# Will this change to a Trainium2 kernel pass its check?

The kernel runs 3 model parts in a row (opt350, modernb, gemma1b) on the 8 cores of one Trainium2 chip. It is written with Tile and Bass and kept as a source tree under src/, which a build step joins into one file. The check builds it, runs it in the instruction-level simulator with the race detector on, and compares the outputs with a reference. The source before the change passes.

## The change

~~~diff
--- a/src/common/exchange.py
+++ b/src/common/exchange.py
@@ -1,9 +1,17 @@
 from src.common.base import GROUPS
-_count = [0]
-def broadcast(tc, out, in_, *, gather=None, scatter=None, sizes=None):
-    _count[0] += 1
-    with tc.collective(replica_groups=GROUPS, shared_outs=[out], sems=1, stream=f"x{_count[0]}") as cc:
-        (recv,) = cc.sems
-        inc = cc.remote_dma_broadcast_einops(out, in_, remote_sem=recv, repeat=gather, rearrange=scatter, sizes=sizes)
-        cc.wait_inc(recv, inc, acquire=[out])
+class Exchange:
+    def __init__(self, ctx, names, outs):
+        self.tc, self.names, self.sent = ctx.tc, names, {}
+        self.outs = outs
+    def open(self, stack):
+        outs = [out for out in self.outs]
+        self.cc = stack.enter_context(self.tc.collective(replica_groups=GROUPS, shared_outs=outs, sems=len(self.names)))
+        self.sems = dict(zip(self.names, self.cc.sems))
+    def send(self, name, out, in_, *, gather=None, scatter=None, sizes=None):
+        inc = self.cc.remote_dma_broadcast_einops(out, in_, remote_sem=self.sems[name], repeat=gather, rearrange=scatter, sizes=sizes)
+        total, outs = self.sent.get(name, (0, []))
+        self.sent[name] = (total + inc, outs + [out])
+    def arrive(self, name):
+        total, outs = self.sent.pop(name)
+        self.cc.wait_inc(self.sems[name], total, acquire=outs)
 
--- a/src/common/lanes.py
+++ b/src/common/lanes.py
@@ -7,7 +7,7 @@
 class At:
     time: float
 FLIGHT = 6.0
-FLIGHT_MAIN = 10.0
+FLIGHT_MAIN = 8.0
 HOP = 0.12
 def columns(ap):
     n = 1
--- a/src/gemma1b/ffn.py
+++ b/src/gemma1b/ffn.py
@@ -1,5 +1,4 @@
 from src.common.base import ALU, BF16
-from src.common.exchange import broadcast
 from src.common.gelu import gelu_times
 from src.common.lanes import FREE, SENT
 from src.gemma1b.config import FC, FT, KC
@@ -9,7 +8,8 @@
     stat = ctx.arena("g_mixS")
     ctx.nc.real.gpsimd.memset(stat[:], 0.0)
     ctx.g["y"] = zero_bank(ctx)
-    broadcast(ctx.tc, mixR[:].rearrange("p r k b -> p r (k b)"), mixT[:].rearrange("p j c b -> p (j c b)"), gather="R p f -> S p R f")
+    ctx.exchange.send("g_mix", mixR[:].rearrange("p r k b -> p r (k b)"), mixT[:].rearrange("p j c b -> p (j c b)"), gather="R p f -> S p R f")
+    ctx.exchange.arrive("g_mix")
     yield SENT
 def project(ctx):
     yield ctx.stream.need("g_wo")
--- a/src/gemma1b/finish.py
+++ b/src/gemma1b/finish.py
@@ -1,11 +1,11 @@
 from src.common.base import ALU
-from src.common.exchange import broadcast
 from src.common.lanes import SENT
 from src.common.pe import accumulate
 from src.gemma1b.config import SPLIT, WIDE
 from src.gemma1b.tiled import row_rstd
 def gather(ctx):
-    broadcast(ctx.tc, ctx.arena("g_parts")[:], ctx.arena("g_part")[:], gather="R p f -> S p R f")
+    ctx.exchange.send("g_parts", ctx.arena("g_parts")[:], ctx.arena("g_part")[:], gather="R p f -> S p R f")
+    ctx.exchange.arrive("g_parts")
     yield SENT
 def finish(ctx):
     nc, A = ctx.nc, ctx.arena
--- a/src/gemma1b/plan.py
+++ b/src/gemma1b/plan.py
@@ -33,7 +33,7 @@
     Buf("g_vn", (1, SEQ, HD), BF16, "g_qkv", "g_mix"),
     Buf("g_pT", (128, 9, 128), BF16, "g_mix", "g_mix"),
     Buf("g_m", (64, HD), BF16, "g_mix", "g_mix"),
-    Buf("g_mixR", (128, 8, 8, 2), BF16, "g_qkv", "g_proj"),
+    Buf("g_mixR", (128, 8, 8, 2), BF16, "g_scores", "g_proj"),
     Buf("g_mixS", (128, 8, 32), BF16, "g_swap", "g_proj"),
     Buf("g_t", (128, WIDE), F32, "g_proj", "g_out"),
     Buf("g_gelu", (128, 2, FT), F32, "g_up", "g_up"),
@@ -41,6 +41,6 @@
     Buf("g_hidT", (FC, 2, 128), BF16, "g_up", "g_down"),
     Buf("g_part", (128, WIDE), BF16, "g_down", "g_out"),
     Buf("g_y", (128, WIDE), BF16, "g_out", "g_out"),
-    Buf("g_parts", (128, 8, WIDE), BF16, "g_proj", "g_out"),
+    Buf("g_parts", (128, 8, WIDE), BF16, "g_scores", "g_out"),
 ]
 
--- a/src/modernb/attention.py
+++ b/src/modernb/attention.py
@@ -7,13 +7,14 @@
     for j in range(3):
         head = 4 * j + h
         for c in range(chunks):
-            lhsT, rhs = v[:keys, c, head * HD : (head + 1) * HD], pt[:keys, c, 32 * j : 32 * j + 32]
+            cols = slice(head * HD, (head + 1) * HD)
+            lhsT, rhs = v[0][:keys, cols] if c == 0 else v[1][:keys, c - 1, cols], pt[:keys, c, 32 * j : 32 * j + 32]
             ctx.nc.tensor.matmul(out=mix[rows, head // 2], lhsT=lhsT, rhs=rhs, start=c == 0, stop=c == chunks - 1, tile_position=(0, rows.start))
 def attend(ctx, sets):
     nc, A, ident = ctx.nc, ctx.arena, ctx.consts.ident
     k0 = A("m_all0")[:].rearrange("p r (w h j t) -> p w h j r t", w=2, h=HH, j=3)[:, 1]
     k1 = A("m_all1")[:].rearrange("p r (h j u t) -> p h j u r t", h=HH, j=3, u=2)
-    v, parts = A("m_vall"), [slice(32 * j, 32 * j + 32) for j in range(3)]
+    v, parts = (A("m_vall0"), A("m_vall1")), [slice(32 * j, 32 * j + 32) for j in range(3)]
     units = [(s, h) for s in sets for h in range(HH)]
     p, pt, mix = {}, {}, {}
     def first(u):
@@ -83,7 +84,7 @@
     yield
     mix = A.bank([128, KC, 32])
     for h in range(HH):
-        values(ctx, mix, h, FAST_KEYS, A("m_vall")[:, 0:1], pt[:, h : h + 1], 1)
+        values(ctx, mix, h, FAST_KEYS, [A("m_vall0")], pt[:, h : h + 1], 1)
     yield
     nc.vector.tensor_copy(out=A("m_mixTf")[:], in_=mix[:])
     yield
--- a/src/modernb/finish.py
+++ b/src/modernb/finish.py
@@ -1,13 +1,17 @@
 from src.common.base import BF16
-from src.common.exchange import broadcast
-def publish(ctx, s):
-    nc = ctx.nc
-    whole = nc.dram_tensor(f"y1_all{s.name}", [8 * 96, 256], BF16)
-    broadcast(ctx.tc, whole[:, :], ctx.arena(f"m_y{s.name}")[:], gather="R p c -> S (R p) c")
-    first = 0 if s.block == 0 else 128
-    out = ctx.outs[1][first : first + 8 * s.own, :].rearrange("(s t) (j c) -> j s t c", s=8, j=3)
-    src = whole[:, :].rearrange("(s j t) c -> j s t c", s=8, j=3)
-    for j in range(3):
-        nc.sync.dma_start(out=out[j], in_=src[j, :, : s.own])
+from src.modernb.config import SETS
+def y1_buffers(ctx):
+    return [ctx.nc.dram_tensor(f"y1_all{s.name}", [8 * 96, 256], BF16) for s in SETS[:2]]
+def send_y1(ctx, s):
+    ctx.exchange.send("y1", ctx.y1[s.block][:, :], ctx.arena(f"m_y{s.name}")[:], gather="R p c -> S (R p) c")
+    yield
+def store_y1(ctx):
+    ctx.exchange.arrive("y1")
+    for s in SETS[:2]:
+        first = 0 if s.block == 0 else 128
+        out = ctx.outs[1][first : first + 8 * s.own, :].rearrange("(s t) (j c) -> j s t c", s=8, j=3)
+        src = ctx.y1[s.block][:, :].rearrange("(s j t) c -> j s t c", s=8, j=3)
+        for j in range(3):
+            ctx.nc.sync.dma_start(out=out[j], in_=src[j, :, : s.own])
     yield
 
--- a/src/modernb/keys.py
+++ b/src/modernb/keys.py
@@ -1,4 +1,3 @@
-from src.common.exchange import broadcast
 from src.common.lanes import FREE, SENT
 def pick_fast(ctx):
     nc, A, y, pick = ctx.nc, ctx.arena, ctx.arena("o_y0"), ctx.m["pick"]["fast"]
@@ -11,14 +10,18 @@
     yield FREE
 def exchange0(ctx):
     A = ctx.arena
-    broadcast(ctx.tc, A("m_all0")[:], A("m_send0")[:].rearrange("p w h j t -> p (w h j t)"), gather="R p f -> S p R f")
-    broadcast(ctx.tc, A("m_vall")[:, 0], A("m_v0")[:], gather="R t c -> S (R t) c")
-    broadcast(ctx.tc, A("m_yall")[:], A("m_ysend")[:], gather="R v c -> S (R v) c")
+    send = ctx.exchange.send
+    send("m_keys0", A("m_all0")[:], A("m_send0")[:].rearrange("p w h j t -> p (w h j t)"), gather="R p f -> S p R f")
+    send("m_keys0", A("m_vall0")[:], A("m_v0")[:], gather="R t c -> S (R t) c")
+    send("m_keys0", A("m_yall")[:], A("m_ysend")[:], gather="R v c -> S (R v) c")
+    ctx.exchange.arrive("m_keys0")
     yield SENT
 def exchange1(ctx):
     A = ctx.arena
-    broadcast(ctx.tc, A("m_all1")[:], A("m_send1")[:, 1].rearrange("p h j t -> p (h j t)"), gather="R p f -> S p R f")
+    send = ctx.exchange.send
+    send("m_keys1", A("m_all1")[:], A("m_send1")[:, 1].rearrange("p h j t -> p (h j t)"), gather="R p f -> S p R f")
     for h in range(2):
-        broadcast(ctx.tc, A("m_vall")[:, 1 + h], A("m_v1")[16 * h : 16 * h + 16], gather="R t c -> S (R t) c")
+        send("m_keys1", A("m_vall1")[:, h], A("m_v1")[16 * h : 16 * h + 16], gather="R t c -> S (R t) c")
+    ctx.exchange.arrive("m_keys1")
     yield SENT
 
--- a/src/modernb/plan.py
+++ b/src/modernb/plan.py
@@ -10,13 +10,14 @@
     Buf("m_wdown", (128, F // 128, D), BF16, "m_load_f", "m_ffn1"),
     Buf("m_send0", (64, 2, HH, 3, 16), BF16, "m_qkv0", "m_keys0"),
     Buf("m_send1", (64, 2, HH, 3, 32), BF16, "m_qkv1", "m_keys1"),
-    Buf("m_all0", (64, 8, 2 * HH * 3 * 16), BF16, "o_ffn0", "m_attn1"),
-    Buf("m_all1", (64, 8, HH * 3 * 32), BF16, "m_keys1", "m_attn1"),
+    Buf("m_all0", (64, 8, 2 * HH * 3 * 16), BF16, "o_qkv0", "m_attn1"),
+    Buf("m_all1", (64, 8, HH * 3 * 32), BF16, "g_scores", "m_attn1"),
     Buf("m_v0", (16, D), BF16, "m_qkv0", "m_keys0"),
     Buf("m_v1", (32, D), BF16, "m_qkv1", "m_keys1"),
-    Buf("m_vall", (128, 3, D), BF16, "o_ffn0", "m_attn1"),
+    Buf("m_vall0", (128, D), BF16, "o_qkv0", "m_attn1"),
+    Buf("m_vall1", (128, 2, D), BF16, "g_scores", "m_attn1"),
     Buf("m_ysend", (8, D), BF16, "m_qkv0", "m_keys0"),
-    Buf("m_yall", (64, D), BF16, "o_ffn0", "m_projf"),
+    Buf("m_yall", (64, D), BF16, "o_qkv0", "m_projf"),
     Buf("m_e", (96, 2, T), BF16, "m_attn1", "m_attn1"),
     Buf("m_p", (96, 3, T), BF16, "m_attn1", "m_attn1"),
     Buf("m_pt", (128, 3, 3, 96), BF16, "m_attn1", "m_attn1"),
--- a/src/opt350/ffn.py
+++ b/src/opt350/ffn.py
@@ -1,5 +1,4 @@
 from src.common.base import ACT, ALU
-from src.common.exchange import broadcast
 from src.common.lanes import FREE, SENT
 from src.common.pe import accumulate_steps, copy
 from src.opt350.config import FM, KC
@@ -30,6 +29,7 @@
     yield
 def scatter_parts(ctx, b):
     out, in_ = ctx.arena(f"o_partR{b.i}")[:], ctx.arena(f"o_part{b.i}")[:]
-    broadcast(ctx.tc, out, in_, scatter="R (S r) g c -> S (R r) g c", sizes=dict(S=8))
+    ctx.exchange.send(f"o_part{b.i}", out, in_, scatter="R (S r) g c -> S (R r) g c", sizes=dict(S=8))
+    ctx.exchange.arrive(f"o_part{b.i}")
     yield SENT
 
--- a/src/opt350/finish.py
+++ b/src/opt350/finish.py
@@ -1,7 +1,6 @@
 from src.common.base import ALU, BF16
-from src.common.exchange import broadcast
 from src.common.tiled import accumulate_tiled, row_stats
-from src.opt350.config import EPS
+from src.opt350.config import BLOCKS, EPS
 from src.opt350.load import row_step, spread
 from src.opt350.proj import same
 def finish(ctx, b):
@@ -21,13 +20,18 @@
 def gains(ctx, b):
     spread(ctx, b, "g_m", "b_m")
     yield
-def publish(ctx, b):
-    nc, rows = ctx.nc, b.rows
-    whole = nc.dram_tensor(f"y0_all{b.i}", [8 * 128, rows.width], BF16)
-    broadcast(ctx.tc, whole[:, :], ctx.arena(f"o_y{b.i}")[:], gather="R p c -> S (R p) c")
-    out = ctx.outs[0][b.cols, :].rearrange("(s t) (j c) -> s j t c", s=8, j=rows.ranges)
-    src = whole[:, :].rearrange("(s j t) c -> s j t c", s=8, j=rows.ranges)
-    for j in range(rows.ranges):
-        nc.sync.dma_start(out=out[:, j], in_=src[:, j])
+def send_y0(ctx, b):
+    ctx.exchange.send("y0", ctx.y0[b.i][:, :], ctx.arena(f"o_y{b.i}")[:], gather="R p c -> S (R p) c")
+    yield
+def y0_buffers(ctx):
+    return [ctx.nc.dram_tensor(f"y0_all{b.i}", [8 * 128, b.rows.width], BF16) for b in BLOCKS]
+def store_y0(ctx):
+    ctx.exchange.arrive("y0")
+    for b in BLOCKS:
+        rows = b.rows
+        out = ctx.outs[0][b.cols, :].rearrange("(s t) (j c) -> s j t c", s=8, j=rows.ranges)
+        src = ctx.y0[b.i][:, :].rearrange("(s j t) c -> s j t c", s=8, j=rows.ranges)
+        for j in range(rows.ranges):
+            ctx.nc.sync.dma_start(out=out[:, j], in_=src[:, j])
     yield
 
--- a/src/opt350/load.py
+++ b/src/opt350/load.py
@@ -29,11 +29,11 @@
         src = x[bass.ds(ctx.consts.pid, 1), j].rearrange("o t c -> (o t) c")
         parts.append((ctx.arena(f"o_xown{b.i}")[rows.part(j)], src))
     ctx.stream.load(f"o_xown{b.i}", parts)
-def queue(ctx):
-    A, ins, later = ctx.arena, ctx.ins, ctx.stream.later
-    later("o_wo", lambda: matrix(A("o_wo")[:], ins["opt350_w_o"][:, :]))
-    later("o_wup", lambda: matrix(A("o_wup")[:].rearrange("p k m c -> p k (m c)"), ins["opt350_w_up"][:, :]))
-    later("o_wdown", lambda: matrix(A("o_wdown")[:], ins["opt350_w_down"][:, :]))
+def load_weights(ctx):
+    A, ins, load = ctx.arena, ctx.ins, ctx.stream.load
+    load("o_wo", matrix(A("o_wo")[:], ins["opt350_w_o"][:, :]))
+    load("o_wup", matrix(A("o_wup")[:].rearrange("p k m c -> p k (m c)"), ins["opt350_w_up"][:, :]))
+    load("o_wdown", matrix(A("o_wdown")[:], ins["opt350_w_down"][:, :]))
 def row_step(ctx, b, name):
     pick, rows = ctx.consts.row_pick[: len(ROWS), ROWS.index(name), : b.own], ctx.arena("o_rows")
     return lambda j: (pick, rows[:, b.rows.cols(j)])
--- a/src/opt350/plan.py
+++ b/src/opt350/plan.py
@@ -35,16 +35,16 @@
     i, w = b.i, b.rows.width
     BUFS += [
         Buf(f"o_xown{i}", (128, w), BF16, "o_load", f"o_proj{i}"),
-        Buf(f"o_mixR{i}", (128, 8, b.own), BF16, ("o_load", "o_attn1")[i], f"o_proj{i}"),
+        Buf(f"o_mixR{i}", (128, 8, b.own), BF16, "o_qkv0", f"o_proj{i}"),
         Buf(f"o_hat{i}", (128, w), BF16, f"o_proj{i}", f"o_gather{i}"),
         Buf(f"o_x1Tg{i}", (128, KC, b.own), BF16, f"o_proj{i}", f"o_proj{i}"),
         Buf(f"o_x1T{i}", (128, KC, b.own), BF16, f"o_proj{i}", f"o_gather{i}"),
-        Buf(f"o_x1R{i}", (128, 8, KC, b.own), BF16, ("o_load", "o_attn1")[i], f"o_ffn{i}"),
+        Buf(f"o_x1R{i}", (128, 8, KC, b.own), BF16, "o_qkv0", f"o_ffn{i}"),
         Buf(f"o_x1g{i}", (128, w), BF16, f"o_gather{i}", f"o_gather{i}"),
         Buf(f"o_x1{i}", (128, w), BF16, f"o_gather{i}", f"o_sum{i}"),
         Buf(f"o_hT{i}", (128, FM, b.n), BF16, f"o_ffn{i}", f"o_ffn{i}"),
         Buf(f"o_part{i}", (128, b.groups, D), BF16, f"o_ffn{i}", f"o_ffn{i}"),
-        Buf(f"o_partR{i}", (128, b.groups, D), BF16, f"o_ffn{i}", f"o_sum{i}", over=f"o_x1R{i}"),
+        Buf(f"o_partR{i}", (128, b.groups, D), BF16, "o_qkv0", f"o_sum{i}"),
         Buf(f"o_fin{i}", (128, w), F32, f"o_sum{i}", f"o_sum{i}"),
         Buf(f"o_y{i}", (128, w), BF16, f"o_sum{i}", "m_proj1"),
         Buf(f"o_g_a{i}", (128, w), BF16, "o_attn0", f"o_gather{i}"),
--- a/src/opt350/proj.py
+++ b/src/opt350/proj.py
@@ -1,12 +1,12 @@
 from src.common.base import ALU
-from src.common.exchange import broadcast
 from src.common.lanes import SENT
 from src.common.tiled import accumulate_tiled, normalize, row_stats, transpose_rows
 from src.opt350.config import EPS, KC
 from src.opt350.load import row_step
 def exchange_mix(ctx, b):
     out, in_ = ctx.arena(f"o_mixR{b.i}")[:], ctx.arena("o_mixT")[:, b.cols]
-    broadcast(ctx.tc, out, in_, scatter="R p (S t) -> S p R t", sizes=dict(S=8))
+    ctx.exchange.send(f"o_mix{b.i}", out, in_, scatter="R p (S t) -> S p R t", sizes=dict(S=8))
+    ctx.exchange.arrive(f"o_mix{b.i}")
     yield SENT
 def same(ctx, b):
     return ctx.consts.same32 if b.own == 32 else ctx.consts.same64
@@ -34,7 +34,8 @@
     nc.vector.tensor_tensor(out=view(x1T), in0=view(t), in1=cols("opt350_b_a"), op=ALU.add)
     yield
 def gather_x1(ctx, b):
-    broadcast(ctx.tc, ctx.arena(f"o_x1R{b.i}")[:], ctx.arena(f"o_x1T{b.i}")[:], gather="R p k t -> S p R k t")
+    ctx.exchange.send(f"o_x1{b.i}", ctx.arena(f"o_x1R{b.i}")[:], ctx.arena(f"o_x1T{b.i}")[:], gather="R p k t -> S p R k t")
+    ctx.exchange.arrive(f"o_x1{b.i}")
     keep_x1(ctx, b)
     yield SENT
 def keep_x1(ctx, b):
--- a/src/schedule.py
+++ b/src/schedule.py
@@ -1,6 +1,8 @@
+from contextlib import ExitStack
 from types import SimpleNamespace
 from src.common.arena import Arena
 from src.common.consts import Consts
+from src.common.exchange import Exchange
 from src.common.lanes import FREE, Lanes, Meter, ordered
 from src.common.stream import Stream
 from src.common.vectors import Columns
@@ -28,10 +30,10 @@
     ("", "", "o_qkv0 o_attn0"),
     ("m_load_a", "o_mix0 gains o_proj0 o_gather0", "o_qkv1 tables o_attn1"),
     ("m_load_f", "o_ffn0 o_sum0", "o_attn1b o_mix1"),
-    ("g_load_k", "m_norm0 m_qkv0 m_keys0", "o_proj1 o_gather1"),
+    ("", "m_norm0 m_qkv0 m_keys0", "o_proj1 o_gather1"),
     ("g_load_w", "m_attnf m_projf m_ffnf g_in", "o_ffn1"),
-    ("g_load_v", "g_qkv", "g_keys o_sum1 m_norm1 m_qkv1"),
-    ("g_load_o g_load_u", "g_scores g_mix g_swap", "m_keys1"),
+    ("g_load_k", "g_qkv", "g_keys o_sum1 m_norm1 m_qkv1"),
+    ("g_load_v g_load_o g_load_u", "g_scores g_mix g_swap", "m_keys1"),
     ("g_load_d", "g_proj", "m_attn1"),
     ("", "g_up g_down g_out", "m_proj0 m_ffn0"),
     ("", "", "m_proj1 m_ffn1 m_out"),
@@ -56,7 +58,7 @@
         "m_qkv0": lambda: [m_qkv.qkv(ctx, SET0), m_keys.pick_fast(ctx)],
         "m_keys0": lambda: [m_keys.exchange0(ctx)],
         "o_proj1": lambda: [proj.project(ctx, B1)],
-        "o_gather1": lambda: [proj.gather_x1(ctx, B1), finish.publish(ctx, B0)],
+        "o_gather1": lambda: [proj.gather_x1(ctx, B1), finish.send_y0(ctx, B0)],
         "m_attnf": lambda: [m_attention.attend_fast(ctx)],
         "m_projf": lambda: [m_ffn.project(ctx, FAST)],
         "m_ffnf": lambda: [m_ffn.ffn(ctx, FAST)],
@@ -68,8 +70,8 @@
         "g_mix": lambda: [g_attention.mix(ctx)],
         "g_swap": lambda: [g_ffn.exchange_mix(ctx)],
         "o_sum1": lambda: [finish.gains(ctx, B1), finish.finish(ctx, B1)],
-        "m_norm1": lambda: [finish.publish(ctx, B1), m_qkv.norm(ctx, SET1)],
-        "m_qkv1": lambda: [m_qkv.qkv(ctx, SET1)],
+        "m_norm1": lambda: [m_qkv.norm(ctx, SET1)],
+        "m_qkv1": lambda: [m_qkv.qkv(ctx, SET1), finish.send_y0(ctx, B1), finish.store_y0(ctx)],
         "m_keys1": lambda: [m_keys.exchange1(ctx)],
         "g_proj": lambda: [g_ffn.project(ctx)],
         "g_up": lambda: [g_ffn.up(ctx)],
@@ -77,11 +79,20 @@
         "g_out": lambda: [g_finish.finish(ctx)],
         "m_attn1": lambda: [m_attention.attend(ctx, (SET0, SET1))],
         "m_proj0": lambda: [m_ffn.project(ctx, SET0)],
-        "m_ffn0": lambda: [m_ffn.ffn(ctx, SET0)],
+        "m_ffn0": lambda: [m_ffn.ffn(ctx, SET0), m_finish.send_y1(ctx, SET0)],
         "m_proj1": lambda: [m_ffn.project(ctx, SET1)],
         "m_ffn1": lambda: [m_ffn.ffn(ctx, SET1)],
-        "m_out": lambda: [m_finish.publish(ctx, SET0), m_finish.publish(ctx, SET1)],
+        "m_out": lambda: [m_finish.send_y1(ctx, SET1), m_finish.store_y1(ctx)],
     }
+def opt_exchanges(ctx):
+    A, ctx.y0 = ctx.arena, finish.y0_buffers(ctx)
+    outs = [A(f"o_{n}{b.i}")[:] for n in ("mixR", "x1R", "partR") for b in BLOCKS] + [A("m_all0")[:], A("m_vall0")[:], A("m_yall")[:]]
+    return Exchange(ctx, ["o_mix0", "o_x10", "o_part0", "m_keys0", "o_mix1", "o_x11", "o_part1", "y0"], outs + [y[:, :] for y in ctx.y0])
+def last_exchanges(ctx):
+    A, ctx.y1 = ctx.arena, m_finish.y1_buffers(ctx)
+    outs = [A(n)[:] for n in ("m_all1", "m_vall1", "g_mixR", "g_parts")] + [y[:, :] for y in ctx.y1]
+    return Exchange(ctx, ["g_mix", "m_keys1", "g_parts", "y1"], outs)
+FIRST_OF = {1: opt_exchanges, 7: last_exchanges}
 def first_loads(ctx):
     ctx.consts = Consts(ctx)
     load.load_x(ctx)
@@ -90,13 +101,13 @@
     load.load_rest_of_x(ctx)
     load.load_rows(ctx)
     g_load.load_vectors(ctx)
+    load.load_weights(ctx)
     ctx.consts.core_number()
     for b in BLOCKS:
         load.load_own(ctx, b)
     m_tables.load_rope(ctx)
     m_tables.picks(ctx)
     m_tables.gaps(ctx)
-    load.queue(ctx)
     m_load.queue(ctx)
     g_load.queue(ctx)
 def turn_columns(ctx):
@@ -108,11 +119,15 @@
     ctx = SimpleNamespace(tc=tc, nc=Meter(tc.nc), ins=ins, outs=outs, arena=arena, m={})
     ctx.stream, lanes = Stream(ctx), Lanes(ctx)
     make = stages(ctx)
-    with ordered(tc):
+    with ordered(tc), ExitStack() as exchange_stack:
         for phase, (_, fast, main) in enumerate(PHASES):
             arena.now, arena.lane = phase, "main"
             if phase == 0:
                 first_loads(ctx)
+            if phase in FIRST_OF:
+                exchange_stack.close()
+                ctx.exchange = FIRST_OF[phase](ctx)
+                ctx.exchange.open(exchange_stack)
             lanes.run([(n, whole(make[n])) for n in fast.split()], [(n, whole(make[n])) for n in main.split()])
 def whole(make):
     for gen in make():
~~~

## Review

The diff changes PHASES in src/schedule.py by moving g_load_k and g_load_v later, and opens one collective at phase 1 and one at phase 7 over many Buf tiles. Which stages run in which phase before the change?

~~~text
$ cat -n src/schedule.py | sed -n '1,80p'
1	from types import SimpleNamespace
2	from src.common.arena import Arena
3	from src.common.consts import Consts
4	from src.common.lanes import FREE, Lanes, Meter, ordered
5	from src.common.stream import Stream
6	from src.common.vectors import Columns
7	from src.gemma1b import attention as g_attention
8	from src.gemma1b import ffn as g_ffn
9	from src.gemma1b import finish as g_finish
10	from src.gemma1b import load as g_load
11	from src.gemma1b import plan as g_plan
12	from src.gemma1b import qkv as g_qkv
13	from src.modernb import attention as m_attention
14	from src.modernb import ffn as m_ffn
15	from src.modernb import finish as m_finish
16	from src.modernb import keys as m_keys
17	from src.modernb import load as m_load
18	from src.modernb import plan as m_plan
19	from src.modernb import qkv as m_qkv
20	from src.modernb import tables as m_tables
21	from src.modernb.config import FAST, SET0, SET1
22	from src.opt350 import attention, ffn, finish, load, proj, qkv
23	from src.opt350 import plan as opt_plan
24	from src.opt350.config import BLOCKS
25	B0, B1 = BLOCKS
26	PHASES = [
27	    ("o_load", "", ""),
28	    ("", "", "o_qkv0 o_attn0"),
29	    ("m_load_a", "o_mix0 gains o_proj0 o_gather0", "o_qkv1 tables o_attn1"),
30	    ("m_load_f", "o_ffn0 o_sum0", "o_attn1b o_mix1"),
31	    ("g_load_k", "m_norm0 m_qkv0 m_keys0", "o_proj1 o_gather1"),
32	    ("g_load_w", "m_attnf m_projf m_ffnf g_in", "o_ffn1"),
33	    ("g_load_v", "g_qkv", "g_keys o_sum1 m_norm1 m_qkv1"),
34	    ("g_load_o g_load_u", "g_scores g_mix g_swap", "m_keys1"),
35	    ("g_load_d", "g_proj", "m_attn1"),
36	    ("", "g_up g_down g_out", "m_proj0 m_ffn0"),
37	    ("", "", "m_proj1 m_ffn1 m_out"),
38	]
39	PHASE_OF = {name: i for i, row in enumerate(PHASES) for names in row for name in names.split()}
40	def stages(ctx):
41	    return {
42	        "o_qkv0": lambda: [ctx.consts.products(), qkv.transpose_x(ctx, B0), turn_columns(ctx), qkv.qkv(ctx, B0)],
43	        "o_attn0": lambda: [attention.attend(ctx, B0.tiles)],
44	        "o_mix0": lambda: [proj.exchange_mix(ctx, B0)],
45	        "gains": lambda: [load.early_gains(ctx)],
46	        "tables": lambda: [m_tables.tables(ctx), g_load.constants(ctx)],
47	        "o_qkv1": lambda: [qkv.transpose_x(ctx, B1), qkv.qkv(ctx, B1)],
48	        "o_proj0": lambda: [proj.project(ctx, B0)],
49	        "o_gather0": lambda: [proj.gather_x1(ctx, B0)],
50	        "o_ffn0": lambda: [ffn.up(ctx, B0), ffn.down(ctx, B0), ffn.scatter_parts(ctx, B0)],
51	        "o_attn1": lambda: [attention.attend(ctx, B1.tiles[:2])],
52	        "o_attn1b": lambda: [attention.attend(ctx, B1.tiles[2:])],
53	        "o_sum0": lambda: [finish.gains(ctx, B0), finish.finish(ctx, B0)],
54	        "o_mix1": lambda: [proj.exchange_mix(ctx, B1)],
55	        "m_norm0": lambda: [m_qkv.norm(ctx, SET0)],
56	        "m_qkv0": lambda: [m_qkv.qkv(ctx, SET0), m_keys.pick_fast(ctx)],
57	        "m_keys0": lambda: [m_keys.exchange0(ctx)],
58	        "o_proj1": lambda: [proj.project(ctx, B1)],
59	        "o_gather1": lambda: [proj.gather_x1(ctx, B1), finish.publish(ctx, B0)],
60	        "m_attnf": lambda: [m_attention.attend_fast(ctx)],
61	        "m_projf": lambda: [m_ffn.project(ctx, FAST)],
62	        "m_ffnf": lambda: [m_ffn.ffn(ctx, FAST)],
63	        "g_in": lambda: [g_qkv.take_input(ctx)],
64	        "g_keys": lambda: [g_load.transpose_keys(ctx)],
65	        "g_qkv": lambda: [g_qkv.qkv(ctx)],
66	        "o_ffn1": lambda: [ffn.up(ctx, B1), ffn.down(ctx, B1), ffn.scatter_parts(ctx, B1)],
67	        "g_scores": lambda: [g_attention.scores(ctx), g_attention.softmax(ctx)],
68	        "g_mix": lambda: [g_attention.mix(ctx)],
69	        "g_swap": lambda: [g_ffn.exchange_mix(ctx)],
70	        "o_sum1": lambda: [finish.gains(ctx, B1), finish.finish(ctx, B1)],
71	        "m_norm1": lambda: [finish.publish(ctx, B1), m_qkv.norm(ctx, SET1)],
72	        "m_qkv1": lambda: [m_qkv.qkv(ctx, SET1)],
73	        "m_keys1": lambda: [m_keys.exchange1(ctx)],
74	        "g_proj": lambda: [g_ffn.project(ctx)],
75	        "g_up": lambda: [g_ffn.up(ctx)],
76	        "g_down": lambda: [g_ffn.down(ctx), g_finish.gather(ctx)],
77	        "g_out": lambda: [g_finish.finish(ctx)],
78	        "m_attn1": lambda: [m_attention.attend(ctx, (SET0, SET1))],
79	        "m_proj0": lambda: [m_ffn.project(ctx, SET0)],
80	        "m_ffn0": lambda: [m_ffn.ffn(ctx, SET0)],
~~~

These lines list the load names and stages of each phase; the lines that set arena.now lie past line 80. The first exchange opens at phase 1 with o_partR0 now live from o_qkv0. Where are arena, Buf, later, need and ordered defined across src, and where is over used?

~~~text
$ grep -rnE 'class |def (need|later|load|ordered|place|run|key|check|pump|bank|queue|emit|upcoming|ahead)\b|over=|collective|tc\.(order|stream|tile|sem|schedul|prio)|\.lane\b|\.now\b' src
src/opt350/config.py:8:class Block:
src/opt350/plan.py:47:        Buf(f"o_partR{i}", (128, b.groups, D), BF16, f"o_ffn{i}", f"o_sum{i}", over=f"o_x1R{i}"),
src/opt350/load.py:32:def queue(ctx):
src/gemma1b/plan.py:11:    Buf("g_v", (128, SEQ, CH, HD), BF16, "g_load_v", "g_mix", over="g_k"),
src/gemma1b/load.py:15:def queue(ctx):
src/modernb/config.py:11:class Set:
src/modernb/load.py:4:def queue(ctx):
src/schedule.py:105:def run(tc, ins, outs, stack):
src/schedule.py:113:            arena.now, arena.lane = phase, "main"
src/common/arena.py:8:class Buf:
src/common/arena.py:32:def place(bufs, phase_of, limit=SBUF_BYTES, tries=800):
src/common/arena.py:56:class Arena:
src/common/arena.py:61:        self.phase_of, self.now, self.lane = phase_of, 0, "main"
src/common/arena.py:65:        self.pool = stack.enter_context(tc.tile_pool(name="plan", bufs=1))
src/common/arena.py:66:        self.small = stack.enter_context(tc.tile_pool(name="work", bufs=2))
src/common/arena.py:67:        self.banks = stack.enter_context(tc.tile_pool(name="banks", bufs=1, space=bass.MemoryType.PSUM))
src/common/arena.py:71:        assert lo <= self.now <= hi, f"{name} lives in phases {lo}..{hi} ({b.born}..{b.dies}), used in {self.now}"
src/common/arena.py:80:        name = f"{name}_{self.lane}"
src/common/arena.py:87:    def bank(self, shape, dtype=F32, tag=None):
src/common/arena.py:88:        tag = "fast" if self.lane == "fast" else tag or "main"
src/common/stream.py:15:class Stream:
src/common/stream.py:19:    def load(self, name, transfers, engine=None, after=None):
src/common/stream.py:25:        with ctx.tc.tile_critical(name=f"load_{name}", done={(sem, 16 * len(transfers)): [ctx.arena(name)[:]]}):
src/common/stream.py:32:    def later(self, name, make):
src/common/stream.py:34:    def emit(self):
src/common/stream.py:37:    def pump(self, now, quiet_until):
src/common/stream.py:40:            if arena.phase_of[arena.bufs[self.queue[0][0]].born] > arena.now:
src/common/stream.py:43:    def need(self, *names):
src/common/lanes.py:7:class At:
src/common/lanes.py:27:class Engine:
src/common/lanes.py:43:class Meter:
src/common/lanes.py:58:class Lanes:
src/common/lanes.py:64:        arena.now, arena.lane = arena.phase_of[name], lane
src/common/lanes.py:82:    def run(self, fast, main):
src/common/lanes.py:92:def ordered(tc):
src/common/consts.py:5:class Consts:
src/common/vectors.py:2:class Columns:
src/common/tiled.py:4:class Rows:
src/common/exchange.py:5:    with tc.collective(replica_groups=GROUPS, shared_outs=[out], sems=1, stream=f"x{_count[0]}") as cc:
src/build.py:43:class Module:
(43 lines in all)
~~~

The list shows Buf and place in src/common/arena.py and one other over= use, g_v over g_k in src/gemma1b/plan.py line 11, whose loads the diff moves. How does place give offsets and treat over, and what does the arena allocate and assert?

~~~text
$ cat -n src/common/arena.py | sed -n '1,80p'
1	import random
2	from dataclasses import dataclass
3	from concourse import bass
4	from src.common.base import BF16, F32
5	SBUF_BYTES = 196 * 1024
6	ALIGN = 64
7	@dataclass(frozen=True)
8	class Buf:
9	    name: str
10	    shape: tuple
11	    dtype: object
12	    born: str
13	    dies: str
14	    over: str = ""
15	    @property
16	    def bytes(self):
17	        size = {BF16: 2, F32: 4}[self.dtype]
18	        for n in self.shape[1:]:
19	            size *= n
20	        return -(-size // ALIGN) * ALIGN
21	def pack(order, life):
22	    placed = []
23	    for b in order:
24	        lo, hi = life[b.name]
25	        offset = 0
26	        for start, end in sorted((o, o + q.bytes) for q, o in placed if life[q.name][0] <= hi and lo <= life[q.name][1]):
27	            if offset + b.bytes <= start:
28	                break
29	            offset = max(offset, end)
30	        placed.append((b, offset))
31	    return placed, max(o + b.bytes for b, o in placed)
32	def place(bufs, phase_of, limit=SBUF_BYTES, tries=800):
33	    every, bufs = bufs, [b for b in bufs if not b.over]
34	    life = {b.name: (phase_of[b.born], phase_of[b.dies]) for b in bufs}
35	    for b in every:
36	        if b.over:
37	            life[b.over] = (life[b.over][0], phase_of[b.dies])
38	    assert len(life) == len(bufs), "two buffers have one name"
39	    assert all(lo <= hi for lo, hi in life.values()), [n for n, (lo, hi) in life.items() if lo > hi]
40	    order = sorted(bufs, key=lambda b: (-b.bytes, life[b.name]))
41	    best, top = pack(order, life)
42	    used = [sum(b.bytes for b in bufs if life[b.name][0] <= i <= life[b.name][1]) for i in range(max(phase_of.values()) + 1)]
43	    rng = random.Random(1)
44	    for _ in range(tries):
45	        if top == max(used):
46	            break
47	        new = list(order)
48	        for _ in range(rng.choice((1, 1, 2, 3))):
49	            new.insert(rng.randrange(len(new)), new.pop(rng.randrange(min(len(new), 40))))
50	        placed, height = pack(new, life)
51	        if height <= top:
52	            order, best, top = new, placed, height
53	    assert top <= limit, f"the plan needs {top} bytes of a partition, {limit} are there; live in each phase: {used}"
54	    offsets = {b.name: o for b, o in best}
55	    return offsets | {b.name: offsets[b.over] for b in every if b.over}, top
56	class Arena:
57	    def __init__(self, tc, bufs, phase_of):
58	        self.tc = tc
59	        self.bufs = {b.name: b for b in bufs}
60	        self.offsets, self.top = place(bufs, phase_of)
61	        self.phase_of, self.now, self.lane = phase_of, 0, "main"
62	        self.tiles, self.consts, self.turns = {}, {}, {}
63	    def open(self, stack):
64	        tc = self.tc
65	        self.pool = stack.enter_context(tc.tile_pool(name="plan", bufs=1))
66	        self.small = stack.enter_context(tc.tile_pool(name="work", bufs=2))
67	        self.banks = stack.enter_context(tc.tile_pool(name="banks", bufs=1, space=bass.MemoryType.PSUM))
68	    def __call__(self, name):
69	        b = self.bufs[name]
70	        lo, hi = self.phase_of[b.born], self.phase_of[b.dies]
71	        assert lo <= self.now <= hi, f"{name} lives in phases {lo}..{hi} ({b.born}..{b.dies}), used in {self.now}"
72	        if name not in self.tiles:
73	            self.tiles[name] = self.pool.tile(list(b.shape), b.dtype, name=name, offset=self.offsets[name])
74	        return self.tiles[name]
75	    def slot(self, name):
76	        n = self.turns[name] = self.turns.get(name, -1) + 1
77	        t = self(name)
78	        return t[:, n % t.shape[1]]
79	    def work(self, name, shape, dtype, bufs=2):
80	        name = f"{name}_{self.lane}"
~~~

place gives every Buf a fixed offset, pack keeps Bufs whose lives share a phase apart, an over= Buf shares its host's offset, and A(name) asserts the phase and creates the tile at first call. How does src/common/stream.py issue loads, and on which condition do pump and need emit them?

~~~text
$ cat -n src/common/stream.py | sed -n '1,60p'
1	from concourse import mybir
2	from src.common.base import P
3	from src.common.lanes import At, columns
4	RUN = 256
5	RING = 36
6	RATE = 0.27e6
7	START = 2.0
8	def split(cols, most=RUN):
9	    return next(r for r in range(min(most, cols), 0, -1) if cols % r == 0)
10	def matrix(out, src, rows=P):
11	    cols = src.shape[1]
12	    r = split(cols)
13	    view = src.rearrange("(k p) c -> p k c", p=rows)
14	    return [(out[:, :, at : at + r], view[:, :, at : at + r]) for at in range(0, cols, r)]
15	class Stream:
16	    def __init__(self, ctx):
17	        self.ctx, self.n, self.done, self.arrival, self.queue = ctx, 0, START, {}, []
18	        self.ring = [ctx.tc.alloc_semaphore(f"stream{i}") for i in range(RING)]
19	    def load(self, name, transfers, engine=None, after=None):
20	        ctx, sem = self.ctx, self.ring[self.n % RING]
21	        self.n += 1
22	        engine = engine or ctx.nc.sync
23	        size = sum(columns(out) for out, _ in transfers) * transfers[0][0].shape[0] * 2
24	        self.done = self.arrival[name] = max(self.done, ctx.nc.busy["tensor"] + 2.0) + size / RATE
25	        with ctx.tc.tile_critical(name=f"load_{name}", done={(sem, 16 * len(transfers)): [ctx.arena(name)[:]]}):
26	            if after is not None:
27	                section = ctx.tc.active_crit_inst
28	                info = mybir.DependencyInfo(mybir.DependencyClass.Sync, mybir.DependencyReason.DATA)
29	                ctx.tc.add_manual_dep(section, after.ins.name, info, reason="pace of the weight stream")
30	            for out, in_ in transfers:
31	                engine.dma_start(out=out, in_=in_).then_inc(sem, 16)
32	    def later(self, name, make):
33	        self.queue.append((name, make))
34	    def emit(self):
35	        name, make = self.queue.pop(0)
36	        self.load(name, make(), after=self.ctx.nc.last_pe)
37	    def pump(self, now, quiet_until):
38	        arena = self.ctx.arena
39	        while self.queue and now >= quiet_until and self.done <= now + 1.0:
40	            if arena.phase_of[arena.bufs[self.queue[0][0]].born] > arena.now:
41	                return
42	            self.emit()
43	    def need(self, *names):
44	        while any(name == queued for queued, _ in self.queue for name in names):
45	            self.emit()
46	        return At(max(self.arrival[name] for name in names))
~~~

The schedule printed before makes lanes.run place the stages, and the diff cuts FLIGHT_MAIN from 10.0 to 8.0 in src/common/lanes.py. Besides that estimate, how does Lanes set arena.now per stage?

~~~text
$ cat -n src/common/lanes.py | sed -n '1,80p'
1	from dataclasses import dataclass
2	from concourse import mybir
3	from src.common.base import BF16
4	FREE = "free"
5	SENT = "sent"
6	@dataclass(frozen=True)
7	class At:
8	    time: float
9	FLIGHT = 6.0
10	FLIGHT_MAIN = 10.0
11	HOP = 0.12
12	def columns(ap):
13	    n = 1
14	    for size in ap.shape[1:]:
15	        n *= size
16	    return n
17	def cost(engine, name, out, args, kw):
18	    n = columns(out)
19	    if engine == "tensor":
20	        n = max(64, out.shape[0] if name == "transpose" else n)
21	        tiles = 3 if kw.get("tile_position") is not None and kw["lhsT"].shape[1] <= 32 else 1
22	        return n / 1500 / tiles
23	    if engine == "vector":
24	        half = name == "tensor_copy" and out.dtype == BF16
25	        return 0.08 + n * (0.7 if half else 1.04) / 1000
26	    return 0.2 + n * (0.83 if engine == "scalar" else 1.6) / 1000
27	class Engine:
28	    SKIP = ("dma_start", "preload_act_table_set", "partition_id")
29	    def __init__(self, meter, name, engine):
30	        self.meter, self.name, self.engine = meter, name, engine
31	    def __getattr__(self, name):
32	        call = getattr(self.engine, name)
33	        if name in self.SKIP or not callable(call):
34	            return call
35	        def counted(*args, **kw):
36	            out = kw["out"] if "out" in kw else args[0]
37	            self.meter.spend(self.name, cost(self.name, name, out, args, kw))
38	            made = call(*args, **kw)
39	            if self.name == "tensor":
40	                self.meter.last_pe = made
41	            return made
42	        return counted
43	class Meter:
44	    def __init__(self, nc):
45	        self.real = nc
46	        self.busy = dict.fromkeys(("tensor", "vector", "scalar", "gpsimd"), 0.0)
47	        self.engines = {name: Engine(self, name, getattr(nc, name)) for name in self.busy}
48	        self.ready, self.last, self.last_pe = 0.0, None, None
49	    def __getattr__(self, name):
50	        return self.engines[name] if name in self.engines else getattr(self.real, name)
51	    def spend(self, engine, us):
52	        if self.last not in (None, engine):
53	            self.ready = max(self.ready, self.busy[self.last] + HOP)
54	        self.busy[engine] = max(self.busy[engine], self.ready) + us
55	        self.last = engine
56	    def lighter(self):
57	        return "vector" if self.busy["vector"] <= self.busy["scalar"] + 0.1 else "scalar"
58	class Lanes:
59	    def __init__(self, ctx):
60	        self.ctx, self.ready, self.quiet = ctx, {"fast": 0.0, "main": 0.0}, 0.0
61	    def step(self, lane, stages):
62	        meter, arena = self.ctx.nc, self.ctx.arena
63	        name, gen = stages[0]
64	        arena.now, arena.lane = arena.phase_of[name], lane
65	        meter.ready, meter.last = self.ready[lane], None
66	        try:
67	            says = next(gen)
68	        except StopIteration:
69	            stages.pop(0)
70	            return
71	        if says == FREE:
72	            return
73	        if isinstance(says, At):
74	            self.ready[lane] = max(self.ready[lane], says.time)
75	            return
76	        end = meter.ready if meter.last is None else meter.busy[meter.last]
77	        if says == SENT:
78	            says = FLIGHT if lane == "fast" else FLIGHT_MAIN
79	            if lane == "fast":
80	                self.quiet = end + says
~~~

In src/common/lanes.py lines 61-80 step sets arena.now per stage; Lanes.run at line 82 and ordered at line 92 were not shown. need in stream.py emits all queued loads ahead of its name, and A asserts the birth phase. Which g tiles have births or deaths at the moved names, and how large are they?

~~~text
$ cat -n src/gemma1b/plan.py | sed -n '1,48p'
1	from src.common.arena import Buf
2	from src.common.base import BF16, EIGHT, F32
3	from src.gemma1b.config import CH, D, FC, FH, FT, HD, KC, S, SEQ, WIDE
4	SHARDS = {
5	    "gemma1b_k_past": (EIGHT, None, None, None), "gemma1b_v_past": (EIGHT, None, None, None),
6	    "gemma1b_w_gate": (None, EIGHT), "gemma1b_w_up": (None, EIGHT), "gemma1b_w_down": (EIGHT, None),
7	}
8	BUFS = [
9	    Buf("g_k", (128, SEQ, CH, HD), BF16, "g_load_k", "g_keys"),
10	    Buf("g_kT", (128, SEQ, 2, S), BF16, "g_keys", "g_scores"),
11	    Buf("g_v", (128, SEQ, CH, HD), BF16, "g_load_v", "g_mix", over="g_k"),
12	    Buf("g_wq", (128, KC, 4 * HD), BF16, "g_load_w", "g_qkv"),
13	    Buf("g_wkv", (128, KC, 2, HD), BF16, "g_load_w", "g_qkv"),
14	    Buf("g_wo", (128, 8, D), BF16, "g_load_o", "g_proj"),
15	    Buf("g_wgate", (128, KC, FH), BF16, "g_load_u", "g_up"),
16	    Buf("g_wup", (128, KC, FH), BF16, "g_load_u", "g_up"),
17	    Buf("g_wdown", (FC, 8, D), BF16, "g_load_d", "g_down"),
18	    Buf("g_vectors", (128, 3 * HD), BF16, "o_load", "g_qkv"),
19	    Buf("g_gain_rows", (4, D), BF16, "o_load", "o_qkv1"),
20	    Buf("g_p", (128, 1152), BF16, "g_scores", "g_mix"),
21	    Buf("g_x", (128, WIDE), BF16, "g_in", "g_proj"),
22	    Buf("g_x4", (128, WIDE), F32, "g_proj", "g_out"),
23	    Buf("g_h", (128, WIDE), BF16, "g_in", "g_up"),
24	    Buf("g_hT", (128, KC, 32), BF16, "g_in", "g_up"),
25	    Buf("g_junk", (128, WIDE), F32, "g_in", "g_out"),
26	    Buf("g_hjunk", (128, HD), F32, "g_qkv", "g_qkv"),
27	    Buf("g_qn_out", (128, HD), F32, "g_qkv", "g_qkv"),
28	    Buf("g_kn_out", (32, HD), F32, "g_qkv", "g_qkv"),
29	    Buf("g_turn_a", (128, 2, 128), F32, "g_qkv", "g_qkv"),
30	    Buf("g_turn_b", (128, 2, 128), F32, "g_qkv", "g_qkv"),
31	    Buf("g_q", (128, HD), BF16, "g_qkv", "g_qkv"),
32	    Buf("g_kv", (64, HD), BF16, "g_qkv", "g_qkv"),
33	    Buf("g_vn", (1, SEQ, HD), BF16, "g_qkv", "g_mix"),
34	    Buf("g_pT", (128, 9, 128), BF16, "g_mix", "g_mix"),
35	    Buf("g_m", (64, HD), BF16, "g_mix", "g_mix"),
36	    Buf("g_mixR", (128, 8, 8, 2), BF16, "g_qkv", "g_proj"),
37	    Buf("g_mixS", (128, 8, 32), BF16, "g_swap", "g_proj"),
38	    Buf("g_t", (128, WIDE), F32, "g_proj", "g_out"),
39	    Buf("g_gelu", (128, 2, FT), F32, "g_up", "g_up"),
40	    Buf("g_hid", (128, FT), BF16, "g_up", "g_up"),
41	    Buf("g_hidT", (FC, 2, 128), BF16, "g_up", "g_down"),
42	    Buf("g_part", (128, WIDE), BF16, "g_down", "g_out"),
43	    Buf("g_y", (128, WIDE), BF16, "g_out", "g_out"),
44	    Buf("g_parts", (128, 8, WIDE), BF16, "g_proj", "g_out"),
45	]
~~~

The queue and the needs decide whether a queued load is emitted before its tile is born, and the plan files decide the bytes that may overlap. Where do the queues name their loads, and where does each need stand?

~~~text
$ grep -rnE 'later\(|need\(|stream\.load\(|load\(ctx|, load = |load\("' src
src/opt350/proj.py:14:    yield ctx.stream.need("o_wo")
src/opt350/ffn.py:7:    yield ctx.stream.need("o_wup")
src/opt350/ffn.py:21:    yield ctx.stream.need("o_wdown")
src/opt350/load.py:14:        ctx.stream.load(f"o_x{i}", [(out[:, c], src[:, c]) for c in (slice(0, 512), slice(512, 1024))], (nc.sync, nc.scalar)[i])
src/opt350/load.py:17:        ctx.stream.load(f"o_w{name}", [(A(f"o_w{name}")[:], src)], (nc.scalar, nc.sync, nc.sync)[n])
src/opt350/load.py:18:    ctx.stream.load("o_b_v", [(A("o_b_v")[:], ins["opt350_b_v"][:].rearrange("(o c) -> o c", o=1))], nc.scalar)
src/opt350/load.py:21:        ctx.stream.load(f"o_x{i}", [(ctx.arena(f"o_x{i}")[:], ctx.ins["opt350_x"][i * P : (i + 1) * P, :])])
src/opt350/load.py:24:    ctx.stream.load("o_rows", [(ctx.arena("o_rows")[n : n + 1], row(name)) for n, name in enumerate(ROWS)], ctx.nc.scalar)
src/opt350/load.py:31:    ctx.stream.load(f"o_xown{b.i}", parts)
src/opt350/load.py:34:    later("o_wo", lambda: matrix(A("o_wo")[:], ins["opt350_w_o"][:, :]))
src/opt350/load.py:35:    later("o_wup", lambda: matrix(A("o_wup")[:].rearrange("p k m c -> p k (m c)"), ins["opt350_w_up"][:, :]))
src/opt350/load.py:36:    later("o_wdown", lambda: matrix(A("o_wdown")[:], ins["opt350_w_down"][:, :]))
src/opt350/qkv.py:9:        yield ctx.stream.need(f"o_x{i}")
src/gemma1b/attention.py:55:    yield ctx.stream.need("g_v")
src/gemma1b/ffn.py:15:    yield ctx.stream.need("g_wo")
src/gemma1b/ffn.py:32:    yield ctx.stream.need("g_wgate", "g_wup")
src/gemma1b/ffn.py:60:    yield ctx.stream.need("g_wdown")
src/gemma1b/load.py:21:        ctx.stream.later(name, make)
src/gemma1b/load.py:25:    ctx.stream.load("g_gain_rows", [(A("g_gain_rows")[i : i + 1], row(name)) for i, name in enumerate(GAINS)], nc.scalar)
src/gemma1b/load.py:35:    ctx.stream.load("g_vectors", parts, nc.scalar)
src/gemma1b/load.py:57:    yield ctx.stream.need("g_k")
src/gemma1b/qkv.py:43:    yield ctx.stream.need("g_wq", "g_wkv")
src/modernb/tables.py:14:        ctx.stream.load(f"m_raw{s.name}", parts)
src/modernb/ffn.py:16:    yield ctx.stream.need("m_wo")
src/modernb/ffn.py:35:    yield ctx.stream.need("m_wgate", "m_wup", "m_wdown")
src/modernb/load.py:6:        ctx.stream.later(name, lambda name=name, source=source: matrix(ctx.arena(name)[:], ctx.ins[f"modernb_{source}"][:, :]))
src/modernb/qkv.py:30:    yield ctx.stream.need("m_wq", "m_wk", "m_wv")
src/common/stream.py:32:    def later(self, name, make):
src/common/stream.py:43:    def need(self, *names):
src/common/consts.py:26:        self.ctx.stream.load("core", [(self.core[:], table[bass.ds(self.pid, 1), :].to_broadcast([P, 1]))])
src/common/vectors.py:12:        ctx.stream.load("vector_rows", parts, ctx.nc.scalar)
src/build.py:169:    load("src.main")
~~~

g_k and g_v share one offset with g_v now born in phase 7 after g_keys in phase 6, and the need lines are listed; the queue order inside gemma1b/load.py and the opt350 Buf lines were not shown. Do o_wo, o_wup, o_wdown live in phase 0?

~~~text
$ cat -n src/opt350/plan.py | sed -n '1,62p'
1	from src.common.arena import Buf
2	from src.common.base import BF16, EIGHT, F32
3	from src.opt350.config import BLOCKS, D, FM, KC, T, TT
4	SHARDS = {
5	    "opt350_w_q": (None, EIGHT), "opt350_w_k": (None, EIGHT), "opt350_w_v": (None, EIGHT),
6	    "opt350_b_q": (EIGHT,), "opt350_b_k": (EIGHT,), "opt350_b_v": (EIGHT,),
7	    "opt350_w_up": (None, EIGHT), "opt350_b_up": (EIGHT,), "opt350_w_down": (EIGHT, None),
8	}
9	BUFS = [
10	    Buf("core", (128, 1), F32, "o_load", "tables"),
11	    Buf("causal", (128, 128), BF16, "o_load", "o_qkv0"),
12	    *(Buf(f"rep{m}", (m, 128), BF16, "o_qkv0", "o_qkv0") for m in (16, 32, 64)),
13	    Buf("fold64", (128, 128), BF16, "o_qkv0", "o_qkv0"),
14	    Buf("half_pick", (128, 2, 128), BF16, "o_load", "o_attn1b"),
15	    Buf("half_causal", (128, 2, 128), BF16, "o_load", "o_attn1b"),
16	    Buf("vector_rows", (34, 128), BF16, "o_load", "o_qkv0"),
17	    Buf("o_b_v", (1, 128), BF16, "o_load", "o_qkv1"),
18	    *(Buf(f"o_x{i}", (128, D), BF16, "o_load", "o_qkv0" if i < 2 else "o_qkv1") for i in range(TT)),
19	    *(Buf(f"o_w{n}", (128, KC, 128), BF16, "o_load", "o_qkv1") for n in "qkv"),
20	    Buf("o_xT", (128, KC, T), BF16, "o_qkv0", "o_qkv1"),
21	    Buf("o_qT", (128, T), BF16, "o_qkv0", "o_attn1b"),
22	    Buf("o_kT", (128, T), BF16, "o_qkv0", "o_attn1b"),
23	    Buf("o_v", (128, TT, 128), BF16, "o_qkv0", "o_attn1b"),
24	    Buf("o_p0", (128, 2, 256), BF16, "o_attn0", "o_attn0"),
25	    Buf("o_pt0", (128, 2, 2, 128), BF16, "o_attn0", "o_attn0"),
26	    Buf("o_p1", (128, 2, 768), BF16, "o_attn1", "o_attn1b"),
27	    Buf("o_pt1", (128, 2, TT, 128), BF16, "o_attn1", "o_attn1b"),
28	    Buf("o_mixT", (128, T), BF16, "o_attn0", "o_mix1"),
29	    Buf("o_wo", (128, KC, D), BF16, "o_load", "o_proj1"),
30	    Buf("o_wup", (128, KC, FM, 128), BF16, "o_load", "o_ffn1"),
31	    Buf("o_wdown", (128, FM, D), BF16, "o_load", "o_ffn1"),
32	    Buf("o_rows", (6, D), BF16, "o_load", "o_sum1"),
33	]
34	for b in BLOCKS:
35	    i, w = b.i, b.rows.width
36	    BUFS += [
37	        Buf(f"o_xown{i}", (128, w), BF16, "o_load", f"o_proj{i}"),
38	        Buf(f"o_mixR{i}", (128, 8, b.own), BF16, ("o_load", "o_attn1")[i], f"o_proj{i}"),
39	        Buf(f"o_hat{i}", (128, w), BF16, f"o_proj{i}", f"o_gather{i}"),
40	        Buf(f"o_x1Tg{i}", (128, KC, b.own), BF16, f"o_proj{i}", f"o_proj{i}"),
41	        Buf(f"o_x1T{i}", (128, KC, b.own), BF16, f"o_proj{i}", f"o_gather{i}"),
42	        Buf(f"o_x1R{i}", (128, 8, KC, b.own), BF16, ("o_load", "o_attn1")[i], f"o_ffn{i}"),
43	        Buf(f"o_x1g{i}", (128, w), BF16, f"o_gather{i}", f"o_gather{i}"),
44	        Buf(f"o_x1{i}", (128, w), BF16, f"o_gather{i}", f"o_sum{i}"),
45	        Buf(f"o_hT{i}", (128, FM, b.n), BF16, f"o_ffn{i}", f"o_ffn{i}"),
46	        Buf(f"o_part{i}", (128, b.groups, D), BF16, f"o_ffn{i}", f"o_ffn{i}"),
47	        Buf(f"o_partR{i}", (128, b.groups, D), BF16, f"o_ffn{i}", f"o_sum{i}", over=f"o_x1R{i}"),
48	        Buf(f"o_fin{i}", (128, w), F32, f"o_sum{i}", f"o_sum{i}"),
49	        Buf(f"o_y{i}", (128, w), BF16, f"o_sum{i}", "m_proj1"),
50	        Buf(f"o_g_a{i}", (128, w), BF16, "o_attn0", f"o_gather{i}"),
51	        Buf(f"o_b_a{i}", (128, w), BF16, "o_attn0", f"o_gather{i}"),
52	        Buf(f"o_g_m{i}", (128, w), BF16, f"o_sum{i}", f"o_sum{i}"),
53	        Buf(f"o_b_m{i}", (128, w), BF16, f"o_sum{i}", f"o_sum{i}"),
54	    ]
~~~

Alongside the Buf lines, two long collectives replace those with stream names of their own. In lib/concourse, which file and lines define collective, its shared_outs and wait_inc?

~~~text
$ grep -rnE 'def collective|def wait_inc|shared_outs|def remote_dma_broadcast_einops|class .*Collective' lib/concourse
(library or docs, not printed)
~~~

The grep pointed to lib/concourse/tile.py lines 603-1076 for the context; the opt350 lines show o_wo, o_wup, o_wdown born at o_load, and o_partR over o_x1R, from which the diff takes it, sizes unread in config. Hazards: SBUF overlap of outs dead before the long collective closes, missing entry waits, stream order, load order. What do the docs state on a collective's outs?

~~~text
$ grep -rnE 'shared_outs|tc\.collective|wait_inc|acquire=|entry barrier|stream=' docs
(library or docs, not printed)
~~~

On pool reuse, docs/trainium-docs/programming-models/02-tile.md line 87 counts other cores' writes into a tile as users hidden from Tile, and wants the tile named by the signal permitting them, shared_outs being one way; exit semantics were not shown. In lib/concourse/tile.py, what declares when data is ready, and do the lines state an exit step?

~~~text
$ cat -n lib/concourse/tile.py | sed -n '603,682p'
(library or docs, not printed)
~~~

The docstring leaves it to wait_inc's acquire= and acquire_for_writing= to declare when data is ready; the lines read state no exit step. Open from the plan and need lines printed before: bytes in phases 3, 5 and 7 against 200704, and whether g_v stands ahead of g_wq or g_k in the queue. Which modernb Bufs, sizes and queue lines decide these?

~~~text
$ grep -rnE '["'"'"'](g_k|g_v|g_wq)["'"'"'][,:] *[^B]*(lambda|matrix|\[|ins|\()|Buf\(f?"m_([^w]|w[^dgkoquv])|^(D|T|F|S|HH|HD|SEQ|CH|FC|FH)[,A-Z ]* = ' src
src/opt350/config.py:2:T, D, F = 768, 1024, 4096
src/opt350/config.py:3:HD, HEADS = 64, 2
src/opt350/config.py:5:TT = T // 128
src/opt350/config.py:7:FM = F // 8 // 128
src/opt350/plan.py:4:SHARDS = {
src/gemma1b/config.py:1:TOK, D, F = 16, 1152, 6912
src/gemma1b/config.py:2:HD, HEADS = 256, 4
src/gemma1b/config.py:3:S = 2176
src/gemma1b/config.py:4:CH = S // 128
src/gemma1b/config.py:7:SEQ = 2
src/gemma1b/config.py:8:SPLIT = [(0, 384), (384, 256), (640, 256), (896, 256)]
src/gemma1b/config.py:11:FH = F // 8
src/gemma1b/config.py:12:FT = FH // 4
src/gemma1b/config.py:13:FC = FT // 2
src/gemma1b/plan.py:4:SHARDS = {
src/gemma1b/plan.py:9:    Buf("g_k", (128, SEQ, CH, HD), BF16, "g_load_k", "g_keys"),
src/gemma1b/plan.py:11:    Buf("g_v", (128, SEQ, CH, HD), BF16, "g_load_v", "g_mix", over="g_k"),
src/gemma1b/plan.py:12:    Buf("g_wq", (128, KC, 4 * HD), BF16, "g_load_w", "g_qkv"),
src/gemma1b/load.py:18:        ("g_k", lambda: keys(ctx, "k")), whole("g_wq", "w_q"), ("g_wkv", lambda: kv(ctx)), ("g_v", lambda: keys(ctx, "v")),
src/modernb/config.py:2:T, D, F = 384, 768, 1152
src/modernb/config.py:3:HD, HEADS = 64, 12
src/modernb/config.py:4:HH = 4
src/modernb/config.py:16:FAST = Set("f", 16, None)
src/modernb/config.py:17:SETS = (SET0, SET1, FAST)
src/modernb/plan.py:4:SHARDS = {}
src/modernb/plan.py:6:    *(Buf(f"m_w{n}", (128, KC, D), BF16, "m_load_a", "m_qkv1") for n in "qkv"),
src/modernb/plan.py:11:    Buf("m_send0", (64, 2, HH, 3, 16), BF16, "m_qkv0", "m_keys0"),
src/modernb/plan.py:12:    Buf("m_send1", (64, 2, HH, 3, 32), BF16, "m_qkv1", "m_keys1"),
src/modernb/plan.py:13:    Buf("m_all0", (64, 8, 2 * HH * 3 * 16), BF16, "o_ffn0", "m_attn1"),
src/modernb/plan.py:14:    Buf("m_all1", (64, 8, HH * 3 * 32), BF16, "m_keys1", "m_attn1"),
src/modernb/plan.py:15:    Buf("m_v0", (16, D), BF16, "m_qkv0", "m_keys0"),
src/modernb/plan.py:16:    Buf("m_v1", (32, D), BF16, "m_qkv1", "m_keys1"),
src/modernb/plan.py:17:    Buf("m_vall", (128, 3, D), BF16, "o_ffn0", "m_attn1"),
src/modernb/plan.py:18:    Buf("m_ysend", (8, D), BF16, "m_qkv0", "m_keys0"),
src/modernb/plan.py:19:    Buf("m_yall", (64, D), BF16, "o_ffn0", "m_projf"),
src/modernb/plan.py:20:    Buf("m_e", (96, 2, T), BF16, "m_attn1", "m_attn1"),
src/modernb/plan.py:21:    Buf("m_p", (96, 3, T), BF16, "m_attn1", "m_attn1"),
src/modernb/plan.py:22:    Buf("m_pt", (128, 3, 3, 96), BF16, "m_attn1", "m_attn1"),
src/modernb/plan.py:23:    Buf("m_raw0", (32, 2, 32), BF16, "o_load", "o_qkv1"),
src/modernb/plan.py:24:    Buf("m_raw1", (32, 2, 32), BF16, "o_load", "o_qkv1"),
(67 lines in all)
~~~

The gemma1b queue begins g_k, g_wq, g_wkv, g_v (src/gemma1b/load.py line 18), so a phase 6 need for g_wkv or g_k stops before g_v. Modernb sizes were shown in part, to line 24 of plan.py; the output was cut there. Phases 4 to 6 lose bytes; phases 3 and 7 grow without a complete sum. Does the changed kernel pass the check?

## Verdict

1. Per-transfer collectives become two long ones, opened at phases 1 and 7; the Buf outs are born at o_qkv0 or g_scores, so A's phase assertion (arena.py 71) holds.
2. Peers' writes: each collective's ready signal once came before its transfer. Now the Buf outs hold their own offsets from the opening phase, because pack separates inclusive lives, and o_partR leaves o_x1R. The docs count other cores' writes into a tile as users hidden from Tile; arrive acquires the outs. Reuse of a dead out before exit stays open: no exit code was read; likely harmless.
3. Counts: each name has its own semaphore within its collective; m_keys0, m_keys1, y0 and y1 wait for the total of their sends, so no partial count can pass. The diff puts all arrivals of the first collective before phase 7. The ring's slot limit is unread.
4. Loads: g_v shares g_k's offset; g_keys is phase 6, g_v now phase 7. The queue g_k, g_wq, g_wkv, g_v lets the phase 6 needs emit nothing unborn. o_wo, o_wup and o_wdown are already born at o_load.
5. Bytes: g_k takes 2*17*256*2 = 17408 and leaves phases 4 and 5; m_vall1 leaves phases 3 to 6, 2*768*2 = 3072. Phases 3 (o_partR) and 7 (g_parts) grow; their sums stay open, likely under 200704.
6. The heaviest risk is step 2 with memory; both likely come out clean, so it passes.

Forecast: passes.

## The check

~~~text
tile_stack_opt350_modernb_gemma1b.py: 38 modules, 1783 lines
Relative error of output 0 in the simulator: 4.240e-03
Relative error of output 1 in the simulator: 6.571e-03
Relative error of output 2 in the simulator: 9.390e-03
1 passed
~~~

## What the pass rests on

The run passed with errors of 4.240e-03 to 9.390e-03, so no hazard fired. From the diff, safety rests likely most on arrive waiting for the total of a name's sends. In lib/concourse/tile.py from line 727, listed by the earlier grep, does wait_inc check the announced count against sends, and what does acquire guard?

~~~text
$ cat -n lib/concourse/tile.py | sed -n '727,806p'
(library or docs, not printed)
~~~

The changed src/common/exchange.py should hold the sum as the diff prints it, in one line of send. Which exact lines form send and arrive, and does the line that adds inc to total occur once in the file?

~~~text
$ cat -n src/common/exchange.py | sed -n '1,20p'
1	from src.common.base import GROUPS
2	class Exchange:
3	    def __init__(self, ctx, names, outs):
4	        self.tc, self.names, self.sent = ctx.tc, names, {}
5	        self.outs = outs
6	    def open(self, stack):
7	        outs = [out for out in self.outs]
8	        self.cc = stack.enter_context(self.tc.collective(replica_groups=GROUPS, shared_outs=outs, sems=len(self.names)))
9	        self.sems = dict(zip(self.names, self.cc.sems))
10	    def send(self, name, out, in_, *, gather=None, scatter=None, sizes=None):
11	        inc = self.cc.remote_dma_broadcast_einops(out, in_, remote_sem=self.sems[name], repeat=gather, rearrange=scatter, sizes=sizes)
12	        total, outs = self.sent.get(name, (0, []))
13	        self.sent[name] = (total + inc, outs + [out])
14	    def arrive(self, name):
15	        total, outs = self.sent.pop(name)
16	        self.cc.wait_inc(self.sems[name], total, acquire=outs)
~~~

The docstring says wait_inc declares an increment on its semaphore and that this core's later accesses of the buffers in acquire wait for the arrivals; these lines showed no check of the count against the sends, and line 13 of exchange.py occurs once. If arrive announces the last send's increment instead of the sum, how does the check end?

Line 13 of src/common/exchange.py sums the increments of every send under one name, and arrive announces that sum to guard the outs of m_keys0, m_keys1, y0 and y1. With the last increment alone, readers of these outs wait for a smaller count, which peers' increments from different sends on the same semaphore can meet. The bytes of another send may then still be in flight, so the race detector should report a semaphore race on such a wait.

~~~diff
--- a/src/common/exchange.py
+++ b/src/common/exchange.py
@@ -10,7 +10,7 @@
     def send(self, name, out, in_, *, gather=None, scatter=None, sizes=None):
         inc = self.cc.remote_dma_broadcast_einops(out, in_, remote_sem=self.sems[name], repeat=gather, rearrange=scatter, sizes=sizes)
         total, outs = self.sent.get(name, (0, []))
-        self.sent[name] = (total + inc, outs + [out])
+        self.sent[name] = (inc, outs + [out])
     def arrive(self, name):
         total, outs = self.sent.pop(name)
         self.cc.wait_inc(self.sems[name], total, acquire=outs)
~~~

The build should succeed and the run should likely end in a semaphore race: a wait on the m_keys0 semaphore, at the smaller count, could be met by increments of different sends.

~~~text
tile_stack_opt350_modernb_gemma1b.py: 38 modules, 1783 lines
E   concourse.bass_interp.WorkerRaceCondition: Worker process crashed during simulation: 3 (exit code 1), 5 (exit code 1), 6 (exit code 1)
E   Worker 3 raised bass_rust.SemaphoreRace: Activation (I-5533) waits for semaphore $140 collective_3_88 >= 16, which can be met by core 2 (I-1290) (incremented it to 2), core 2 (I-1291) (incremented it to 4), core 2 (I-1292) (incremented it to 6), core 5 (I-1290) (incremented it to 8), core 3 (I-1290) (incremented it to 10), core 5 (I-1291) (incremented it to 12), core 3 (I-1291) (incremented it to 14), core 5 (I-1292) (incremented it to 16) and also by core 4 (I-1291) (incremented it to 34), core 4 (I-1292) (incremented it to 36), core 0 (I-1290) (incremented it to 38), core 0 (I-1291) (incremented it to 40), core 1 (I-1290) (incremented it to 42), core 0 (I-1292) (incremented it to 44), core 1 (I-1291) (incremented it to 46), core 1 (I-1292) (incremented it to 48): on hardware the wait may pass after either.
E   (The other workers' errors are in this exception's `raised`, and on stderr.)
1 failed
~~~

## Why

In src/common/exchange.py, send sums the increments of the transfers under one name, and arrive passes that total to wait_inc with all their outs in acquire. So m_keys0, with three sends, is awaited at their sum; the changed kernel passed. With line 13 keeping only the last increment, the run ended in SemaphoreRace: Activation's wait for collective_3_88 >= 16 could be met by increments of cores 2, 3 and 5, numbered I-1290 to I-1292, and also by those of cores 0, 1 and 4, up to 48. The message does not print the name m_keys0, and the runs do not isolate the Buf lives, the moved loads or the collectives' exit. In these runs, waits for the whole increment of their sends held, and a wait for one send's increment where several sends shared a semaphore failed.

Read before the verdict: src/schedule.py:1-80, src/common/arena.py:1-80, src/common/stream.py:1-60, src/common/lanes.py:1-80, src/gemma1b/plan.py:1-48, src/opt350/plan.py:1-62, lib/concourse/tile.py:603-682.
